# Will this change to a Trainium2 kernel pass its check?

The kernel runs 3 model parts in a row (tinyllama, hgrn, minicpm2) on the 8 cores of one Trainium2 chip. It is written with Tile and Bass and kept as a source tree under src/, which a build step joins into one file. The check builds it, runs it in the instruction-level simulator with the race detector on, and compares the outputs with a reference. The source before the change passes.

## The change

~~~diff
--- a/src/common/boxes.py
+++ b/src/common/boxes.py
@@ -1,23 +1,21 @@
 from src.common.arena import Buf
-from src.common.chunks import COUNT, HALF, HALVES, WIDTH
+from src.common.chunks import COUNT, HALF, WIDTH
 from src.common.types import BF16, CORES, F32, P
 HID_TILES = 8
 PLAN = [
     *[Buf(f"box{c}{i}", (P, CORES * 2 * WIDTH), BF16, "start", "end") for c in range(COUNT) for i in range(2)],
     *[Buf(f"row_box{c}{i}", (CORES, WIDTH), F32, "start", "end") for c in range(COUNT) for i in range(2)],
-    *[Buf(f"y_box{i}", (HALF, CORES, 2 * P), BF16, "start", "end") for i in range(HALVES)],
     Buf("hid_box", (P, CORES * HID_TILES * WIDTH), BF16, "start", "end"),
 ]
 class Boxes:
     def __init__(self, arena):
         self.wide = [[arena.take(f"box{c}{i}") for i in range(2)] for c in range(COUNT)]
         self.rows = [[arena.take(f"row_box{c}{i}") for i in range(2)] for c in range(COUNT)]
-        self.y = [arena.take(f"y_box{i}") for i in range(HALVES)]
         self.hid = arena.take("hid_box")
         self.turn, self.row_turn = [0] * COUNT, [0] * COUNT
     def all(self):
         pairs = [box for kind in (self.wide, self.rows) for pair in kind for box in pair]
-        return [box[:] for box in (*pairs, *self.y, self.hid)]
+        return [box[:] for box in (*pairs, self.hid)]
     def next(self, c, width=WIDTH, parts=2):
         box = self.wide[c][self.turn[c] % 2]
         self.turn[c] += 1
@@ -26,6 +24,12 @@
         box = self.rows[c][self.row_turn[c] % 2]
         self.row_turn[c] += 1
         return box[:]
+    def outputs(self):
+        n = CORES * 2 * P
+        flat = [self.hid[0:HALF, i * n : (i + 1) * n] for i in range(CORES * HID_TILES * WIDTH // n)]
+        spare, busy = self.wide[0][(self.turn[0] + 1) % 2], self.wide[1][(self.turn[1] + 1) % 2]
+        flat += [spare[0:HALF, 0:n], busy[0:HALF, n // 2 : n + n // 2]]
+        return [x.rearrange("p (r f) -> p r f", r=CORES) for x in flat]
     def hidden(self, first, tiles):
         lo, n = first * CORES * WIDTH, tiles * CORES * WIDTH
         return self.hid[:, lo : lo + n].rearrange("p (r i t) -> p r i t", r=CORES, i=tiles)
--- a/src/common/outputs.py
+++ b/src/common/outputs.py
@@ -1,16 +1,22 @@
+from src.common.arena import each
 from src.common.chunks import HALF, HALVES, WIDTH
 from src.common.types import BF16, P
-def send(kit, c, y, tok, out):
-    nc = kit.nc
-    ps = kit.bank("tr", [HALF, HALVES, 2, P], dtype=BF16)
-    for i in range(HALVES):
-        for j in range(2):
-            nc.tensor.transpose(ps[:, i, j, :], y[:, j, i * HALF : (i + 1) * HALF], kit.consts.ident[:])
-    nc.scalar.copy(tok[:], ps[:].rearrange("p i j f -> p i (j f)"))
-    owners = out.shape[-1] // (2 * P)
-    for i, got in enumerate(kit.boxes.y):
-        kit.line.gather(got[:], tok[:, i, :], "R p f -> S p R f")
+PLAN = [b for layer in range(2) for b in each(f"y_tok{layer}_", (HALF, HALVES, 2 * P), BF16, "h_close", "m_close")]
+class Outputs:
+    def __init__(self, kit):
+        self.kit, self.places = kit, kit.boxes.outputs()
+    def turn(self, layer, c, y):
+        nc = self.kit.nc
+        tok = self.kit.take(f"y_tok{layer}_{c}")
+        ps = self.kit.bank("tr", [HALF, HALVES, 2, P], dtype=BF16)
+        for i in range(HALVES):
+            for j in range(2):
+                nc.tensor.transpose(ps[:, i, j, :], y[:, j, i * HALF : (i + 1) * HALF], self.kit.consts.ident[:])
+        nc.scalar.copy(tok[:], ps[:].rearrange("p i j f -> p i (j f)"))
+        return tok
+    def store(self, c, i, tok, out):
+        got, owners = self.places.pop(0), out.shape[-1] // (2 * P)
+        self.kit.line.gather(got, tok[:, i, :], "R p f -> S p R f")
         lo = c * WIDTH + i * HALF
-        store = nc.sync.dma_start(out=out[lo : lo + HALF, :].rearrange("p (r f) -> p r f", r=owners), in_=got[:, 0:owners, :])
-    return store
+        self.kit.nc.sync.dma_start(out=out[lo : lo + HALF, :].rearrange("p (r f) -> p r f", r=owners), in_=got[:, 0:owners, :])
 
--- a/src/hgrn/close.py
+++ /dev/null
@@ -1,4 +0,0 @@
-from src.common import outputs
-def store(kit, c):
-    return outputs.send(kit, c, kit.kept["h_y"][c], kit.take(f"h_y_tok{c}"), kit.outs[1])
-
--- a/src/hgrn/enter.py
+++ b/src/hgrn/enter.py
@@ -1,17 +1,21 @@
 from src.common import norms
 from src.common.exchange import ROWS
 from src.common.types import ACT
-def run(kit, c):
+def prepare(kit, c):
     nc = kit.nc
     y = kit.kept["t_y"][c]
-    gy, sq, ss = (kit.take(f"h_{name}{c}") for name in ("gy", "sq0", "ss0"))
+    gy, sq = kit.take(f"h_gy{c}"), kit.take(f"h_sq0{c}")
     nc.scalar.activation(sq[:], y[:], ACT.Square)
     for j in range(2):
         nc.vector.tensor_scalar_mul(gy[:, j, :], y[:, j, :], kit.vectors.col("h_g_a", j))
+    kit.kept["h_ready"] = (gy, sq)
+def send(kit, c):
+    (gy, sq), ss = kit.kept.pop("h_ready"), kit.take(f"h_ss0{c}")
     norms.square_sums(kit, [sq[:, j, :] for j in range(2)], ss[:])
     gy_all, ss_all = kit.boxes.next(c), kit.boxes.next_row(c)
+    kit.line.gather(gy_all, gy[:])
+    landed = kit.line.last
     kit.line.gather(ss_all, ss[:], ROWS)
-    kit.line.gather(gy_all, gy[:])
     kit.kept.setdefault("h_in", []).append((gy_all, ss_all))
-    return kit.line.last
+    return landed
 
--- a/src/hgrn/oproj.py
+++ b/src/hgrn/oproj.py
@@ -13,7 +13,7 @@
     got = kit.boxes.next(c)[0:CT]
     kit.line.gather(got, kit.kept["h_mixT"][c][:])
     kit.kept.setdefault("h_mix_all", []).append(got)
-def run(kit, c, after=None):
+def run(kit, c):
     nc = kit.nc
     w, mix, y = kit.kept["h_w_o"], kit.kept["h_mix_all"][c], kit.kept["t_y"][c]
     t = mix.shape[-1]
@@ -25,10 +25,10 @@
         nc.vector.scalar_tensor_tensor(x1[:, j, :], ps[:, j, :], kit.vectors.col("h_b_o", j), y[:, j, :], ALU.add, ALU.add)
         nc.vector.tensor_scalar_mul(gx[:, j, :], x1[:, j, :], kit.vectors.col("h_g_m", j))
     nc.scalar.activation(sq[:], x1[:], ACT.Square)
+    gx_all, ss_all = kit.boxes.next(c), kit.boxes.next_row(c)
+    kit.line.gather(gx_all, gx[:])
     norms.square_sums(kit, [sq[:, j, :] for j in range(2)], ss[:])
-    gx_all, ss_all = kit.boxes.next(c), kit.boxes.next_row(c)
     kit.line.gather(ss_all, ss[:], ROWS)
-    kit.line.gather(gx_all, gx[:], after=after)
     kit.kept.setdefault("h_x1", []).append(x1)
     kit.kept.setdefault("h_feed", []).append((gx_all, ss_all))
 
--- a/src/hgrn/plan.py
+++ b/src/hgrn/plan.py
@@ -9,24 +9,23 @@
     Buf("h_w_o", (CT, 2 * CORES, OWN), BF16, "t_attend", "h_mix"),
     *weights.bufs("h_w_gate", KT, HID, 1, "t_attend", "h_ffn"),
     *weights.bufs("h_w_up", KT, HID, 1, "t_attend", "h_ffn"),
-    *weights.bufs("h_w_down", CORES * len(HID_TILES), OWN, 1, "h_project", "h_ffn"),
+    *weights.bufs("h_w_down", CORES * len(HID_TILES), OWN, 1, "h_project", "h_close"),
     Buf("h_half_bias", (CT, 2), F32, "start", "h_mix"),
-    *each("h_gy", (P, 2, WIDTH), BF16, "t_ffn1", "h_project"),
-    *each("h_sq0", (P, 2, WIDTH), BF16, "t_ffn1", "h_project"),
-    *each("h_ss0", (1, WIDTH), F32, "t_ffn1", "h_project"),
+    *each("h_gy", (P, 2, WIDTH), BF16, "t_ffn1", "h_mix"),
+    *each("h_sq0", (P, 2, WIDTH), BF16, "t_ffn1", "h_mix"),
+    *each("h_ss0", (1, WIDTH), F32, "t_ffn1", "h_mix"),
     *each("h_rstd0_col", (HALF, HALVES), F32, "h_project", "h_mix"),
     *each("h_rstd0", (P, WIDTH), F32, "h_project", "h_mix"),
     *[Buf(f"h_{name}{m}", (CT, 3 if name == "pre" else 1, WIDTH), F32, "h_project", "h_mix") for m in range(2) for name in SCRATCH],
     *[b for m in range(2) for b in each(f"h_trail{m}_", (CT, 1, WIDTH), F32, "h_project", "h_mix")],
     *each("h_mixT", (CT, 2, WIDTH), BF16, "h_project", "h_mix"),
     *each("h_x1", (P, 2, WIDTH), F32, "h_mix", "h_close"),
-    *each("h_sq", (P, 2, WIDTH), BF16, "h_mix", "h_mix"),
+    *each("h_sq", (P, 2, WIDTH), BF16, "h_mix", "h_ffn"),
     *each("h_gx", (P, 2, WIDTH), BF16, "h_mix", "h_ffn"),
     *each("h_ss", (1, WIDTH), F32, "h_mix", "h_ffn"),
     *each("h_rstd_col", (HALF, HALVES), F32, "h_ffn", "h_ffn"),
     *each("h_rstd", (P, WIDTH), F32, "h_ffn", "h_ffn"),
-    *each("h_hid", (P, len(HID_TILES), WIDTH), BF16, "h_ffn", "h_ffn"),
-    *each("h_y", (P, 2, WIDTH), BF16, "h_ffn", "m_ffn"),
-    *each("h_y_tok", (HALF, HALVES, OWN), BF16, "m_attend", "m_ffn"),
+    *each("h_hid", (P, len(HID_TILES), WIDTH), BF16, "h_ffn", "h_close"),
+    *each("h_y", (P, 2, WIDTH), BF16, "h_ffn", "m_close"),
 ]
 
--- a/src/hgrn/project.py
+++ b/src/hgrn/project.py
@@ -16,17 +16,20 @@
     rstd, mixT = kit.take(f"h_rstd0{c}"), kit.take(f"h_mixT{c}")
     factors = norms.Factors(kit, ss_all[0:OWNERS, :], kit.take(f"h_rstd0_col{c}"), rstd, D)
     kit.kept.setdefault("h_mixT", []).append(mixT)
-    return [lambda m=m: tile(kit, c, m, gy_all, factors, mixT) for m in range(2)]
-def tile(kit, c, m, gy_all, factors, mixT):
+    banks = {}
+    out = []
+    for m in range(2):
+        out += [lambda m=m, i=i: group(kit, m, i, gy_all, factors, banks) for i in (2, 1, 0)]
+        out.append(lambda m=m: scan(kit, c, m, [banks.pop((m, i)) for i in range(3)], rstd, mixT))
+    return out
+def group(kit, m, i, gy_all, factors, banks):
     w = kit.kept["h_w_yuf"]
-    ps = [kit.bank("acc", [CT, mixT.shape[-1]]) for _ in range(3)]
-    if m == 0:
+    if m == 0 and i == 2:
         factors.sums()
-    for i in (2, 1, 0):
-        accumulate(kit.nc, ps[i][:], [(w.at(k, i * CH + m * CT, CT), gy_all[:, k // 2, k % 2, :]) for k in range(KT)])
-        if m == 0 and i == 2:
-            factors.spread()
-    scan(kit, c, m, ps, factors.out, mixT)
+    ps = banks[m, i] = kit.bank("acc", [CT, factors.out.shape[-1]])
+    accumulate(kit.nc, ps[:], [(w.at(k, i * CH + m * CT, CT), gy_all[:, k // 2, k % 2, :]) for k in range(KT)])
+    if m == 0 and i == 2:
+        factors.spread()
 def scan(kit, c, m, ps, rstd, mixT):
     nc = kit.nc
     pre, side, keep, lose, feed = (kit.arena.again(f"h_{name}{m}") for name in ("pre", "side", "keep", "lose", "feed"))
--- a/src/minicpm2/attention.py
+++ b/src/minicpm2/attention.py
@@ -1,7 +1,7 @@
 from src.common import softmax
 from src.common.types import BF16, P
 from src.minicpm2.config import E, G, HEADS, PAIRS, PAST, POS_TILES
-def run(kit):
+def scores(kit):
     nc = kit.nc
     qb, kT = kit.kept.pop("m_qb"), kit.kept.pop("m_kT")
     s = kit.bank("wide", [HEADS, 1024])
@@ -17,9 +17,10 @@
         nc.tensor.transpose(ps[:, slot, :], p[:, j * P : (j + 1) * P], kit.consts.ident[0:HEADS, 0:HEADS])
     nc.vector.tensor_copy(pT[:, 0 : POS_TILES + 1, :], ps[:])
     nc.vector.tensor_mul(diag[:, 0, :], kit.consts.ident[0:HEADS, 0:HEADS], p[:, PAST : PAST + 1].to_broadcast([HEADS, HEADS]))
-    mix(kit, pT, diag)
-def mix(kit, pT, diag):
+    kit.kept["m_weights"] = (pT, diag)
+def mix(kit):
     nc = kit.nc
+    pT, diag = kit.kept.pop("m_weights")
     values = kit.kept["m_v_sb"][:].rearrange("p b n -> p (b n)")
     ps = kit.bank("acc", [P, 3, HEADS])
     nc.tensor.matmul(ps[:, 0:2, :], kit.kept["m_v_rep"][:], diag[:], start=True, stop=False)
--- a/src/minicpm2/oproj.py
+++ b/src/minicpm2/oproj.py
@@ -6,7 +6,7 @@
 def loads(kit):
     kit.kept["m_w_o"] = w = kit.take("m_w_o")
     return [whole(w, kit.ins["minicpm2_w_o"].rearrange("(g e) n -> e g n", e=E))]
-def run(kit, after=None):
+def run(kit):
     nc = kit.nc
     w, mix, part, got = kit.kept.pop("m_w_o"), kit.take("m_mix"), kit.take("m_part"), kit.boxes.next(COUNT - 1, B, KT)
     one = kit.bank("acc", [E, B * G])
@@ -16,7 +16,7 @@
     for m in range(KT):
         accumulate(nc, ps[:, m, :], [(w[:, g, m * P : (m + 1) * P], mix[:, :, g]) for g in range(G)])
     nc.scalar.copy(part[:], ps[:])
-    kit.line.gather(got, part[:], after=after)
+    kit.line.gather(got, part[:])
     kit.kept["m_x1"] = x1 = kit.take("m_x1")
     add_parts(kit, got, kit.kept["m_x"], x1[:])
 def add_parts(kit, got, x, out):
--- a/src/minicpm2/plan.py
+++ b/src/minicpm2/plan.py
@@ -17,7 +17,7 @@
     Buf("m_rot", (P, P), BF16, "start", "m_qkv"),
     Buf("m_pick", (P, E), BF16, "start", "m_mix"),
     Buf("m_spread", (B, HEADS), BF16, "start", "m_attend"),
-    Buf("m_qb", (P, (PAIRS + 1) * HEADS), BF16, "h_close", "m_attend"),
+    Buf("m_qb", (P, (PAIRS + 1) * HEADS), BF16, "h_ffn", "m_attend"),
     Buf("m_sq", (P, KT, B), BF16, "m_qkv", "m_ffn"),
     Buf("m_xg", (P, KT, B), F32, "m_qkv", "m_qkv"),
     Buf("m_h", (P, KT, B), BF16, "m_qkv", "m_qkv"),
@@ -30,7 +30,7 @@
     Buf("m_top", (HEADS, 1), F32, "m_attend", "m_attend"),
     Buf("m_sum", (HEADS, 1), F32, "m_attend", "m_attend"),
     Buf("m_pT", (P, POS_TILES + 3, HEADS), BF16, "m_attend", "m_attend"),
-    Buf("m_diag", (HEADS, 2, HEADS), BF16, "h_close", "m_attend"),
+    Buf("m_diag", (HEADS, 2, HEADS), BF16, "h_ffn", "m_attend"),
     Buf("m_halves", (P, HEADS), BF16, "m_attend", "m_mix"),
     Buf("m_mix", (E, B, G), BF16, "m_mix", "m_mix"),
     Buf("m_part", (P, KT, B), BF16, "m_mix", "m_ffn"),
--- a/src/schedule.py
+++ b/src/schedule.py
@@ -1,13 +1,13 @@
-from src.common import boxes, consts, steps, workspace
+from src.common import boxes, consts, outputs, steps, workspace
 from src.common.arena import Arena
 from src.common.banks import Banks
 from src.common.chunks import COUNT
 from src.common.evac import Evac
 from src.common.exchange import Line
 from src.common.kit import Kit
+from src.common.outputs import Outputs
 from src.common.stream import Stream
 from src.common.types import PE
-from src.hgrn import close as h_close
 from src.hgrn import enter as h_enter
 from src.hgrn import ffn as h_ffn
 from src.hgrn import oproj as h_oproj
@@ -23,7 +23,6 @@
 from src.minicpm2 import qkv as m_qkv
 from src.minicpm2 import setup as m_setup
 from src.tinyllama import attention as t_attention
-from src.tinyllama import close as t_close
 from src.tinyllama import embed as t_embed
 from src.tinyllama import ffn as t_ffn
 from src.tinyllama import oproj as t_oproj
@@ -31,7 +30,7 @@
 from src.tinyllama import qkv as t_qkv
 from src.tinyllama import vectors as t_vectors
 def run(tc, ins, outs):
-    plan = [*consts.PLAN, *workspace.PLAN, *boxes.PLAN, *t_plan.PLAN, *h_plan.PLAN, *m_plan.PLAN]
+    plan = [*consts.PLAN, *workspace.PLAN, *boxes.PLAN, *outputs.PLAN, *t_plan.PLAN, *h_plan.PLAN, *m_plan.PLAN]
     with tc.sbuf_pool(name="arena", bufs=1) as sbuf, tc.psum_pool(name="banks", bufs=1) as psum:
         arena = Arena(sbuf, plan)
         mail = boxes.Boxes(arena)
@@ -71,46 +70,54 @@
     for c in range(COUNT):
         mark = t_oproj.run(kit, c)
     push(late[6:] + t_ffn.down_loads(kit), after=mark)
-    steps.run(t_ffn.gate_up(kit, 0).wave_steps(4))
-    second = t_ffn.gate_up(kit, 1)
-    tail = second.steps()
-    steps.run(tail[:1])
+    wave = t_ffn.gate_up(kit, 0).wave_steps(4)
+    steps.run(wave[:1])
     push(h_project.loads(kit) + h_oproj.loads(kit) + h_ffn.loads(kit))
-    steps.run(t_ffn.down(kit, 0))
-    second.hold = h_enter.run(kit, 0)
-    steps.run(tail[1:])
-    push(m_cache.key_loads(kit))
-    steps.run(t_ffn.down(kit, 1))
+    steps.run(wave[1:])
 def second_layer(kit):
     push = kit.stream.push
-    push(h_ffn.down_loads(kit))
+    ahead = t_ffn.gate_up(kit, 1)
+    tail = ahead.steps()
+    steps.run(tail[:1])
+    steps.run(t_ffn.down(kit, 0))
+    h_enter.prepare(kit, 0)
+    steps.run(tail[1:2])
+    ahead.hold = h_enter.send(kit, 0)
+    steps.run(tail[2:])
+    push(h_ffn.down_loads(kit) + m_cache.key_loads(kit) + m_qkv.loads(kit))
     steps.run(h_project.steps(kit, 0))
     h_oproj.send(kit, 0)
-    h_enter.run(kit, 1)
-    stored = t_close.store(kit, 0)
-    h_oproj.run(kit, 0, after=stored)
+    steps.run(t_ffn.down(kit, 1))
+    h_enter.prepare(kit, 1)
+    h_oproj.run(kit, 0)
+    h_enter.send(kit, 1)
+    m_cache.turn_keys(kit, Evac(kit.nc), range(0, 4))
     steps.run(h_project.steps(kit, 1))
     h_oproj.send(kit, 1)
-    push(m_qkv.loads(kit) + m_cache.value_loads(kit))
-    steps.run(h_ffn.gate_up(kit, 0).steps())
-    stored = t_close.store(kit, 1)
-    h_oproj.run(kit, 1)
-    m_cache.turn_keys(kit, Evac(kit.nc))
+    push(m_cache.value_loads(kit))
     m_setup.blanks(kit)
     m_qkv.double(kit)
-    second = h_ffn.gate_up(kit, 1)
-    second.hold = stored
-    steps.run(second.steps())
+    steps.run(h_ffn.gate_up(kit, 0).steps())
+    h_oproj.run(kit, 1)
     steps.run(h_ffn.down(kit, 0))
+    m_cache.turn_keys(kit, Evac(kit.nc), range(4, 12))
+    steps.run(h_ffn.gate_up(kit, 1).steps())
+    push(m_oproj.loads(kit) + m_ffn.loads(kit))
     steps.run(h_ffn.down(kit, 1))
-    push(m_oproj.loads(kit) + m_ffn.loads(kit))
 def third_layer(kit):
     m_qkv.enter(kit)
+    done = Outputs(kit)
+    toks = [[done.turn(layer, c, kit.kept[name][c]) for c in range(COUNT)] for layer, name in enumerate(("t_y", "h_y"))]
     m_qkv.run(kit)
-    m_attention.run(kit)
-    stored = h_close.store(kit, 0)
-    m_oproj.run(kit, after=stored)
+    m_attention.scores(kit)
+    for c in range(COUNT):
+        for i in range(2):
+            done.store(c, i, toks[0][c], kit.outs[0])
+    m_attention.mix(kit)
+    m_oproj.run(kit)
+    for c in range(COUNT):
+        for i in range(2):
+            done.store(c, i, toks[1][c], kit.outs[1])
     m_ffn.run(kit)
-    h_close.store(kit, 1)
     m_close.run(kit)
 
--- a/src/tinyllama/close.py
+++ /dev/null
@@ -1,4 +0,0 @@
-from src.common import outputs
-def store(kit, c):
-    return outputs.send(kit, c, kit.kept["t_y"][c], kit.take(f"t_y_tok{c}"), kit.outs[0])
-
--- a/src/tinyllama/oproj.py
+++ b/src/tinyllama/oproj.py
@@ -29,10 +29,10 @@
     nc.scalar.activation(sq[:], ps[:], ACT.Square)
     for j in range(2):
         nc.vector.tensor_scalar_mul(gx[:, j, :], ps[:, j, :], kit.vectors.col("t_g_m", j))
+    gx_all, ss_all = kit.boxes.next(c), kit.boxes.next_row(c)
+    kit.line.gather(gx_all, gx[:])
     norms.square_sums(kit, [sq[:, j, :] for j in range(2)], ss[:])
-    gx_all, ss_all = kit.boxes.next(c), kit.boxes.next_row(c)
     kit.line.gather(ss_all, ss[:], ROWS)
-    kit.line.gather(gx_all, gx[:])
     kit.kept.setdefault("t_x1", []).append(x1)
     kit.kept.setdefault("t_feed", []).append((gx_all, ss_all))
     return first
--- a/src/tinyllama/plan.py
+++ b/src/tinyllama/plan.py
@@ -35,9 +35,8 @@
     *each("t_rstd", (P, WIDTH), F32, "t_ffn", "t_ffn1"),
     *weights.bufs("t_w_gate", KT, HID, GU_PARTS, "start", "t_ffn1"),
     *weights.bufs("t_w_up", KT, HID, GU_PARTS, "start", "t_ffn1"),
-    *weights.bufs("t_w_down", CORES * len(HID_TILES), OWN, 2, "start", "t_ffn1"),
-    *each("t_hid", (P, len(HID_TILES), WIDTH), BF16, "t_ffn", "t_ffn1"),
-    *each("t_y", (P, 2, WIDTH), BF16, "t_ffn1", "h_mix"),
-    *each("t_y_tok", (HALF, HALVES, OWN), BF16, "h_project", "h_mix"),
+    *weights.bufs("t_w_down", CORES * len(HID_TILES), OWN, 2, "start", "h_project"),
+    *each("t_hid", (P, len(HID_TILES), WIDTH), BF16, "t_ffn", "h_project"),
+    *each("t_y", (P, 2, WIDTH), BF16, "t_ffn", "m_close"),
 ]
 
~~~

## Review

The diff moves the last phases of many tiles, for example h_gy to h_mix, t_y to m_close and h_w_down to h_close, and adds y_tok tiles. src/common/arena.py is imported by src/common/boxes.py in the diff. How does Arena place a Buf from its first and last phase, and when does it let bytes be shared?

~~~text
$ cat -n src/common/arena.py | sed -n '1,80p'
1	from dataclasses import dataclass
2	from concourse import mybir
3	from src.common.chunks import COUNT
4	from src.common.epochs import INDEX
5	ALIGN = 64
6	LIMIT = 207 * 1024
7	@dataclass(frozen=True)
8	class Buf:
9	    name: str
10	    shape: tuple
11	    dtype: object
12	    born: str
13	    dies: str
14	    @property
15	    def bytes(self):
16	        n = mybir.dt.size(self.dtype)
17	        for extent in self.shape[1:]:
18	            n *= extent
19	        return -(-n // ALIGN) * ALIGN
20	    def meets(self, other):
21	        return INDEX[self.born] <= INDEX[other.dies] and INDEX[other.born] <= INDEX[self.dies]
22	def each(name, shape, dtype, born, dies):
23	    return [Buf(f"{name}{c}", shape, dtype, born, dies) for c in range(COUNT)]
24	def pack(bufs):
25	    at, placed = {}, []
26	    for b in sorted(bufs, key=lambda b: (INDEX[b.born] - INDEX[b.dies], -b.bytes)):
27	        taken = sorted((at[p.name], at[p.name] + p.bytes) for p in placed if p.meets(b))
28	        spot = 0
29	        for lo, hi in taken:
30	            if spot + b.bytes <= lo:
31	                break
32	            spot = max(spot, hi)
33	        at[b.name] = spot
34	        placed.append(b)
35	    top = max(at[b.name] + b.bytes for b in bufs)
36	    assert top <= LIMIT, f"the plan needs {top} bytes a partition"
37	    return at
38	class Arena:
39	    def __init__(self, pool, bufs):
40	        self.pool, self.bufs, self.at = pool, {b.name: b for b in bufs}, pack(bufs)
41	        assert len(self.bufs) == len(bufs), "two buffers of one name"
42	    def take(self, name):
43	        b = self.bufs.pop(name)
44	        return self.pool.tile(list(b.shape), b.dtype, name=name, offset=self.at[name])
45	    def again(self, name):
46	        b = self.bufs[name]
47	        return self.pool.tile(list(b.shape), b.dtype, name=name, offset=self.at[name])
48	    def take_chunks(self, name, count):
49	        return [self.take(f"{name}{i}") for i in range(count)]
~~~

Arena packs by INDEX of born and dies and lets bytes overlap where two ranges do not meet; take and again pass the offset to pool.tile. The diff names phases h_project, h_mix, h_ffn, h_close, m_attend and m_close. Where is INDEX from src.common.epochs, and which Buf lines carry these phases?

~~~text
$ grep -rnE 'INDEX =|EPOCHS|"start",|"(h_close|h_ffn|h_mix)", "|", "(h_close|h_ffn|h_project|m_qkv)"' src
src/minicpm2/plan.py:8:    *weights.bufs("m_k_sb", B, POS_TILES * E, CACHE_PARTS, "h_project", "h_ffn"),
src/minicpm2/plan.py:9:    Buf("m_v_sb", (P, B, POS_TILES * E), BF16, "h_ffn", "m_attend"),
src/minicpm2/plan.py:10:    Buf("m_kT", (P, PAIRS, ROW), BF16, "h_ffn", "m_attend"),
src/minicpm2/plan.py:11:    Buf("m_w_once", (P, KT, (G + 2) * E), BF16, "h_mix", "h_ffn"),
src/minicpm2/plan.py:12:    Buf("m_w_qkv", (P, KT, QKV), BF16, "h_ffn", "m_qkv"),
src/minicpm2/plan.py:13:    Buf("m_w_o", (E, G, D), BF16, "h_ffn", "m_mix"),
src/minicpm2/plan.py:14:    *weights.bufs("m_w_gate", KT, HID, 1, "h_close", "m_ffn"),
src/minicpm2/plan.py:15:    *weights.bufs("m_w_up", KT, HID, 1, "h_close", "m_ffn"),
src/minicpm2/plan.py:16:    Buf("m_w_down", (P, HID_TILES, D), BF16, "h_close", "m_ffn"),
src/minicpm2/plan.py:17:    Buf("m_rot", (P, P), BF16, "start", "m_qkv"),
src/minicpm2/plan.py:18:    Buf("m_pick", (P, E), BF16, "start", "m_mix"),
src/minicpm2/plan.py:19:    Buf("m_spread", (B, HEADS), BF16, "start", "m_attend"),
src/minicpm2/plan.py:20:    Buf("m_qb", (P, (PAIRS + 1) * HEADS), BF16, "h_close", "m_attend"),
src/minicpm2/plan.py:22:    Buf("m_xg", (P, KT, B), F32, "m_qkv", "m_qkv"),
src/minicpm2/plan.py:23:    Buf("m_h", (P, KT, B), BF16, "m_qkv", "m_qkv"),
src/minicpm2/plan.py:24:    Buf("m_rstd_col", (B, 1), F32, "m_qkv", "m_qkv"),
src/minicpm2/plan.py:25:    Buf("m_rstd", (P, B), F32, "m_qkv", "m_qkv"),
src/minicpm2/plan.py:26:    Buf("m_raw", (P, G + 1, B), BF16, "m_qkv", "m_qkv"),
src/minicpm2/plan.py:33:    Buf("m_diag", (HEADS, 2, HEADS), BF16, "h_close", "m_attend"),
src/common/epochs.py:2:    "start",
src/common/epochs.py:19:INDEX = {name: i for i, name in enumerate(ORDER)}
src/common/consts.py:5:    Buf("ident", (P, P), BF16, "start", "end"),
src/common/consts.py:6:    Buf("ident_f32", (P, P), F32, "start", "end"),
src/common/consts.py:7:    Buf("mask", (P, P), BF16, "start", "t_attend"),
src/common/consts.py:8:    Buf("turn", (P, P), BF16, "start", "m_attend"),
src/common/consts.py:9:    Buf("ones_col", (P, 1), BF16, "start", "end"),
src/common/consts.py:10:    Buf("minus_half", (P, 1), F32, "start", "end"),
src/common/consts.py:11:    Buf("ones_rows", (8, P), F32, "start", "end"),
src/common/consts.py:12:    Buf("vec_rows", (P, P), BF16, "start", "t_qkv"),
src/common/consts.py:13:    Buf("vecs", (P, P), F32, "start", "end"),
src/common/boxes.py:6:    *[Buf(f"box{c}{i}", (P, CORES * 2 * WIDTH), BF16, "start", "end") for c in range(COUNT) for i in range(2)],
src/common/boxes.py:7:    *[Buf(f"row_box{c}{i}", (CORES, WIDTH), F32, "start", "end") for c in range(COUNT) for i in range(2)],
src/common/boxes.py:8:    *[Buf(f"y_box{i}", (HALF, CORES, 2 * P), BF16, "start", "end") for i in range(HALVES)],
src/common/boxes.py:9:    Buf("hid_box", (P, CORES * HID_TILES * WIDTH), BF16, "start", "end"),
src/common/workspace.py:6:    *[Buf(f"glu_both{i}", (P, 2, WIDTH), F32, "start", "end") for i in range(RING)],
src/common/workspace.py:7:    *[Buf(f"glu_act{i}", (P, WIDTH), F32, "start", "end") for i in range(RING)],
src/tinyllama/plan.py:8:    *[Buf(f"t_x{j}", (P, D), BF16, "start", "start") for j in range(TILES)],
src/tinyllama/plan.py:9:    Buf("norm_junk0", (P, D), BF16, "start", "start"),
src/tinyllama/plan.py:10:    Buf("norm_junk1", (P, D), BF16, "start", "start"),
src/tinyllama/plan.py:11:    Buf("t_gain_raw", (P, KT), BF16, "start", "start"),
(68 lines in all)
~~~

The printed part shows src/common/epochs.py:2 opening ORDER with start and line 19 building INDEX; the order itself was not shown. src/minicpm2/plan.py:10 gives m_kT h_ffn to m_attend, untouched by the diff, while the diff calls turn_keys before h_project.steps of chunk 1. What does turn_keys take, read and write?

~~~text
$ cat -n src/minicpm2/cache.py | sed -n '1,60p'
1	from src.common.stream import whole
2	from src.common.types import BF16, P
3	from src.common.weights import Weights
4	from src.minicpm2.config import B, CACHE_PARTS, E, PAIRS, PAST, POS_TILES
5	def source(kit, which):
6	    return kit.ins[f"minicpm2_{which}_past"][:, 0].rearrange("b (p j) e -> p b (j e)", p=P)
7	def key_loads(kit):
8	    kit.kept["m_k_sb"] = w = Weights(kit, "m_k_sb", B, CACHE_PARTS)
9	    return w.loads((0, source(kit, "k")))
10	def value_loads(kit):
11	    kit.kept["m_v_sb"] = tile = kit.take("m_v_sb")
12	    return [whole(tile, source(kit, "v"))]
13	def turn_keys(kit, evac, pairs=range(PAIRS)):
14	    nc = kit.nc
15	    kT = kit.kept.get("m_kT")
16	    if kT is None:
17	        kT = kit.kept["m_kT"] = kit.take("m_kT")
18	    keys = kit.kept["m_k_sb"]
19	    for i in pairs:
20	        ps = kit.bank("tr", [P, POS_TILES, P], dtype=BF16)
21	        for j in range(POS_TILES):
22	            for half in range(2):
23	                nc.tensor.transpose(ps[E * half : E * half + E, j, :], keys.at(2 * i + half, j * E, E), kit.consts.ident[:])
24	        evac.copy(kT[:, i, 0:PAST], ps[:].rearrange("p j n -> p (j n)"))
~~~

The grep showed src/common/epochs.py:2 as the head of the phase list and line 19 as INDEX, without the phases between. The diff's new lifetimes, and those of m_kT at src/minicpm2/plan.py:10, depend on that list. Which phases lie between start and end, in which order, and how many?

~~~text
$ cat -n src/common/epochs.py | sed -n '1,20p'
1	ORDER = (
2	    "start",
3	    "t_qkv",
4	    "t_attend",
5	    "t_mix",
6	    "t_ffn",
7	    "t_ffn1",
8	    "h_project",
9	    "h_mix",
10	    "h_ffn",
11	    "h_close",
12	    "m_qkv",
13	    "m_attend",
14	    "m_mix",
15	    "m_ffn",
16	    "m_close",
17	    "end",
18	)
19	INDEX = {name: i for i, name in enumerate(ORDER)}
~~~

ORDER puts h_project, h_mix, h_ffn, h_close, m_qkv and m_attend in that sequence, and turn_keys at cache.py:15-17 takes m_kT on its first call. The diff puts that call before h_project.steps of chunk 1, whose tiles the diff's src/hgrn/plan.py hunk ends at h_mix. Which HGRN tiles end there, and how large are they?

~~~text
$ cat -n src/hgrn/plan.py | sed -n '1,33p'
1	from src.common import weights
2	from src.common.arena import Buf, each
3	from src.common.chunks import HALF, HALVES, WIDTH
4	from src.common.types import BF16, CORES, F32, P
5	from src.hgrn.config import CH, CT, D, HID, HID_TILES, KT, OWN
6	SCRATCH = ("pre", "side", "keep", "lose", "feed")
7	PLAN = [
8	    *weights.bufs("h_w_yuf", KT, 3 * CH, 1, "t_attend", "h_mix"),
9	    Buf("h_w_o", (CT, 2 * CORES, OWN), BF16, "t_attend", "h_mix"),
10	    *weights.bufs("h_w_gate", KT, HID, 1, "t_attend", "h_ffn"),
11	    *weights.bufs("h_w_up", KT, HID, 1, "t_attend", "h_ffn"),
12	    *weights.bufs("h_w_down", CORES * len(HID_TILES), OWN, 1, "h_project", "h_ffn"),
13	    Buf("h_half_bias", (CT, 2), F32, "start", "h_mix"),
14	    *each("h_gy", (P, 2, WIDTH), BF16, "t_ffn1", "h_project"),
15	    *each("h_sq0", (P, 2, WIDTH), BF16, "t_ffn1", "h_project"),
16	    *each("h_ss0", (1, WIDTH), F32, "t_ffn1", "h_project"),
17	    *each("h_rstd0_col", (HALF, HALVES), F32, "h_project", "h_mix"),
18	    *each("h_rstd0", (P, WIDTH), F32, "h_project", "h_mix"),
19	    *[Buf(f"h_{name}{m}", (CT, 3 if name == "pre" else 1, WIDTH), F32, "h_project", "h_mix") for m in range(2) for name in SCRATCH],
20	    *[b for m in range(2) for b in each(f"h_trail{m}_", (CT, 1, WIDTH), F32, "h_project", "h_mix")],
21	    *each("h_mixT", (CT, 2, WIDTH), BF16, "h_project", "h_mix"),
22	    *each("h_x1", (P, 2, WIDTH), F32, "h_mix", "h_close"),
23	    *each("h_sq", (P, 2, WIDTH), BF16, "h_mix", "h_mix"),
24	    *each("h_gx", (P, 2, WIDTH), BF16, "h_mix", "h_ffn"),
25	    *each("h_ss", (1, WIDTH), F32, "h_mix", "h_ffn"),
26	    *each("h_rstd_col", (HALF, HALVES), F32, "h_ffn", "h_ffn"),
27	    *each("h_rstd", (P, WIDTH), F32, "h_ffn", "h_ffn"),
28	    *each("h_hid", (P, len(HID_TILES), WIDTH), BF16, "h_ffn", "h_ffn"),
29	    *each("h_y", (P, 2, WIDTH), BF16, "h_ffn", "m_ffn"),
30	    *each("h_y_tok", (HALF, HALVES, OWN), BF16, "m_attend", "m_ffn"),
31	]
~~~

Open hazard: m_kT (born h_ffn) may share bytes with tiles ending at h_mix, such as h_w_yuf, h_half_bias, h_rstd0, the pre to feed scratch and h_mixT, per src/hgrn/plan.py:8-21. The new group and scan in the diff's src/hgrn/project.py use some of them. Which are taken or touched per chunk, and by which engines?

~~~text
$ cat -n src/hgrn/project.py | sed -n '1,60p'
1	from src.common import norms
2	from src.common.matmul import accumulate
3	from src.common.types import ACT, ALU
4	from src.common.weights import Weights, rows
5	from src.hgrn.config import CH, CT, D, KT, OWNERS, SHIFT
6	def loads(kit):
7	    kit.kept["h_w_yuf"] = w = Weights(kit, "h_w_yuf", KT, 1)
8	    return w.loads(*[(i * CH, rows(kit.ins[f"hgrn_w_{name}"])) for i, name in enumerate("yuf")])
9	def biases(kit):
10	    half = kit.take("h_half_bias")
11	    c = kit.vectors.at["h_b_f"]
12	    kit.nc.vector.tensor_scalar(half[:], kit.vectors.cols[0:CT, c : c + 2], SHIFT, 0.5, ALU.add, ALU.mult)
13	    kit.kept["h_half_bias"] = half
14	def steps(kit, c):
15	    gy_all, ss_all = kit.kept["h_in"][c]
16	    rstd, mixT = kit.take(f"h_rstd0{c}"), kit.take(f"h_mixT{c}")
17	    factors = norms.Factors(kit, ss_all[0:OWNERS, :], kit.take(f"h_rstd0_col{c}"), rstd, D)
18	    kit.kept.setdefault("h_mixT", []).append(mixT)
19	    return [lambda m=m: tile(kit, c, m, gy_all, factors, mixT) for m in range(2)]
20	def tile(kit, c, m, gy_all, factors, mixT):
21	    w = kit.kept["h_w_yuf"]
22	    ps = [kit.bank("acc", [CT, mixT.shape[-1]]) for _ in range(3)]
23	    if m == 0:
24	        factors.sums()
25	    for i in (2, 1, 0):
26	        accumulate(kit.nc, ps[i][:], [(w.at(k, i * CH + m * CT, CT), gy_all[:, k // 2, k % 2, :]) for k in range(KT)])
27	        if m == 0 and i == 2:
28	            factors.spread()
29	    scan(kit, c, m, ps, factors.out, mixT)
30	def scan(kit, c, m, ps, rstd, mixT):
31	    nc = kit.nc
32	    pre, side, keep, lose, feed = (kit.arena.again(f"h_{name}{m}") for name in ("pre", "side", "keep", "lose", "feed"))
33	    trail = kit.take(f"h_trail{m}_{c}")
34	    for i in range(3):
35	        nc.vector.tensor_mul(pre[:, i, :], ps[i][:], rstd[0:CT])
36	    nc.scalar.activation(side[:, 0], pre[:, 0, :], ACT.Silu)
37	    nc.scalar.activation(keep[:, 0], pre[:, 2, :], ACT.Tanh, bias=kit.kept["h_half_bias"][:, m : m + 1], scale=0.5)
38	    nc.vector.tensor_scalar(lose[:, 0], keep[:, 0], -0.5, 0.5, ALU.mult, ALU.add)
39	    nc.vector.tensor_scalar(keep[:, 0], keep[:, 0], 0.5, 0.5, ALU.mult, ALU.add)
40	    nc.vector.scalar_tensor_tensor(feed[:, 0], pre[:, 1, :], kit.vectors.col("h_b_u", m, CT), lose[:, 0], ALU.add, ALU.mult)
41	    before = kit.kept.get(f"h_state{m}")
42	    start = 0.0 if before is None else before[:, 0, -1:]
43	    nc.vector.tensor_tensor_scan(trail[:, 0], keep[:, 0], feed[:, 0], start, ALU.mult, ALU.add)
44	    kit.kept[f"h_state{m}"] = trail
45	    nc.vector.tensor_mul(mixT[:, m, :], trail[:, 0], side[:, 0])
~~~

scan reads the chunk 0 trail as before at src/hgrn/project.py:41-43, takes pre to feed anew with again at line 32, and reads h_half_bias at line 37; under the diff, chunk 1 does so after m_kT is taken. What does the library do when a tile is placed on bytes of an earlier, still-used tile?

~~~text
$ grep -rnE 'overlap|released|def tile\(|deadlock|[Cc]ycle' lib/concourse
(library or docs, not printed)
~~~

The printed matches under lib/concourse were mostly about hardware timing, with a deadlock callback in tile_scheduler_rust.pyi:110-118, so the rule for tiles placed on the same bytes was not shown. The arena passes offset to pool.tile at arena.py:44. Do the docs state what a tile with an offset waits for, and how deadlock is reported?

~~~text
$ grep -rnE 'offset=|[Dd]eadlock|TileReleased|release[sd]? .*(tile|slot)|overlapping.*tile|tile.*overlap' docs
(library or docs, not printed)
~~~

The docs matches name programming-models/02-tile.md: lines 48-62 treat tiles placed with offset, line 206 a deadlock at compile in a manual_schedule region, when an instruction on an engine kept in written order needs a slot that nothing but a later one on that engine frees. What exactly must the first write of m_kT wait for, and what becomes of a read of an older tile after it?

~~~text
$ cat -n docs/trainium-docs/programming-models/02-tile.md | sed -n '44,68p'
(library or docs, not printed)
~~~

02-tile.md says of tiles placed with offset that a first write waits for the last use of the tiles already written on those bytes, so a shared byte between m_kT and a tile used by chunk 1 could close a circle. Whether bytes are shared turns on sizes in arena.pack. What are PAIRS, ROW, WIDTH, CT, HID and the other constants, and what does weights.bufs build?

~~~text
$ grep -rnE '^(COUNT|HALF|HALVES|WIDTH|PAST|ROW|PAIRS|CT|CH|HID|HID_TILES|KT|D|OWN|P|CORES|[A-Z, ]*(P|D|E|G|HID|CORES|PAST|ROW|OWN|WIDTH|POS_TILES|CACHE_PARTS|GU_PARTS|QKV|RING|B|TILES)[A-Z, ]*) =|def bufs|return .*Buf\(' src
src/minicpm2/config.py:2:B = 24
src/minicpm2/config.py:3:PAIRS = 12
src/minicpm2/config.py:4:D = 1536
src/minicpm2/config.py:5:KT = 12
src/minicpm2/config.py:6:G = 3
src/minicpm2/config.py:7:E = 64
src/minicpm2/config.py:8:PAST = 640
src/minicpm2/config.py:9:POS_TILES = 5
src/minicpm2/config.py:10:CACHE_PARTS = 4
src/minicpm2/config.py:11:HEADS = B * G
src/minicpm2/config.py:12:HID = 480
src/minicpm2/config.py:13:HID_TILES = 4
src/minicpm2/config.py:14:SCALE = 0.125
src/minicpm2/config.py:15:DEPTH = 0.194
src/minicpm2/config.py:16:OWNERS = 6
src/minicpm2/config.py:17:SHARDS = {
src/minicpm2/plan.py:5:ROW = PAST + 1
src/minicpm2/plan.py:6:QKV = G * 2 * E + 2 * E + E
src/minicpm2/plan.py:7:PLAN = [
src/minicpm2/ffn.py:8:SKIP = (HID_TILES - 1) * P - STARTS[-1]
src/common/arena.py:5:ALIGN = 64
src/common/arena.py:23:    return [Buf(f"{name}{c}", shape, dtype, born, dies) for c in range(COUNT)]
src/common/banks.py:3:RINGS = {"acc": (0, 1, 2, 3, 4, 5), "wide": (0, 2, 4), "tr": (6, 7)}
src/common/stream.py:3:RING = 24
src/common/epochs.py:1:ORDER = (
src/common/epochs.py:19:INDEX = {name: i for i, name in enumerate(ORDER)}
src/common/consts.py:3:MASKED = -1.0e30
src/common/consts.py:4:PLAN = [
src/common/chunks.py:1:TOKENS = 384
src/common/chunks.py:2:COUNT = 2
src/common/chunks.py:3:WIDTH = TOKENS // COUNT
src/common/chunks.py:4:HALF = 96
src/common/chunks.py:5:HALVES = WIDTH // HALF
src/common/weights.py:8:def bufs(name, k, n, parts, born, dies, p=P):
src/common/weights.py:9:    return [Buf(f"{name}.{i}", (p, b - a, n), BF16, born, dies) for i, (a, b) in enumerate(part_sizes(k, parts))]
src/common/boxes.py:4:HID_TILES = 8
src/common/boxes.py:5:PLAN = [
src/common/exchange.py:3:CHIP = [list(range(CORES))]
src/common/exchange.py:4:MOVES = 48
src/common/exchange.py:5:SPREAD = "R p j t -> S p R j t"
(74 lines in all)
~~~

WIDTH is 192, PAIRS 12 and ROW 641, so m_kT needs 12*641*2 = 15384 bytes, 15424 after alignment; the two halves of turn_keys cover all pairs. HGRN and TinyLlama sizes were not among the printed lines. Which sizes and which long-lived Bufs decide where pack puts m_kT and what lies beneath it?

~~~text
$ grep -rnE '^(OWN|HID|HID_TILES|CH|CT|GU_PARTS|RING|KT|D|TILES) =|"start", "(t_ffn|t_ffn1|h_mix|m_ffn|m_close)"|"(t_mix|t_ffn|t_ffn1|h_ffn|h_close)", "(h_project|h_mix|m_[a-z]+)"|"(t_qkv|t_attend)", "(t_ffn1|h_[a-z]+|m_[a-z]+)"' src
src/minicpm2/config.py:4:D = 1536
src/minicpm2/config.py:5:KT = 12
src/minicpm2/config.py:12:HID = 480
src/minicpm2/config.py:13:HID_TILES = 4
src/minicpm2/plan.py:9:    Buf("m_v_sb", (P, B, POS_TILES * E), BF16, "h_ffn", "m_attend"),
src/minicpm2/plan.py:10:    Buf("m_kT", (P, PAIRS, ROW), BF16, "h_ffn", "m_attend"),
src/minicpm2/plan.py:12:    Buf("m_w_qkv", (P, KT, QKV), BF16, "h_ffn", "m_qkv"),
src/minicpm2/plan.py:13:    Buf("m_w_o", (E, G, D), BF16, "h_ffn", "m_mix"),
src/minicpm2/plan.py:14:    *weights.bufs("m_w_gate", KT, HID, 1, "h_close", "m_ffn"),
src/minicpm2/plan.py:15:    *weights.bufs("m_w_up", KT, HID, 1, "h_close", "m_ffn"),
src/minicpm2/plan.py:16:    Buf("m_w_down", (P, HID_TILES, D), BF16, "h_close", "m_ffn"),
src/minicpm2/plan.py:20:    Buf("m_qb", (P, (PAIRS + 1) * HEADS), BF16, "h_close", "m_attend"),
src/minicpm2/plan.py:33:    Buf("m_diag", (HEADS, 2, HEADS), BF16, "h_close", "m_attend"),
src/common/stream.py:3:RING = 24
src/common/boxes.py:4:HID_TILES = 8
src/common/workspace.py:4:RING = 2
src/tinyllama/config.py:2:D = 2048
src/tinyllama/config.py:3:KT = 16
src/tinyllama/config.py:6:HID = 704
src/tinyllama/config.py:7:OWN = 256
src/tinyllama/config.py:8:HID_TILES = ((0, 128), (128, 128), (256, 128), (384, 128), (512, 128), (640, 64))
src/tinyllama/config.py:9:TILES = 3
src/tinyllama/config.py:11:GU_PARTS = 4
src/tinyllama/plan.py:30:    *each("t_x1", (P, 2, WIDTH), F32, "t_mix", "h_project"),
src/tinyllama/plan.py:36:    *weights.bufs("t_w_gate", KT, HID, GU_PARTS, "start", "t_ffn1"),
src/tinyllama/plan.py:37:    *weights.bufs("t_w_up", KT, HID, GU_PARTS, "start", "t_ffn1"),
src/tinyllama/plan.py:38:    *weights.bufs("t_w_down", CORES * len(HID_TILES), OWN, 2, "start", "t_ffn1"),
src/tinyllama/plan.py:40:    *each("t_y", (P, 2, WIDTH), BF16, "t_ffn1", "h_mix"),
src/hgrn/config.py:2:D = 1536
src/hgrn/config.py:3:KT = 12
src/hgrn/config.py:5:OWN = 256
src/hgrn/config.py:6:CH = 192
src/hgrn/config.py:7:CT = 96
src/hgrn/config.py:8:HID = 512
src/hgrn/config.py:9:HID_TILES = tuple((i * 128, 128) for i in range(4))
src/hgrn/plan.py:8:    *weights.bufs("h_w_yuf", KT, 3 * CH, 1, "t_attend", "h_mix"),
src/hgrn/plan.py:9:    Buf("h_w_o", (CT, 2 * CORES, OWN), BF16, "t_attend", "h_mix"),
src/hgrn/plan.py:10:    *weights.bufs("h_w_gate", KT, HID, 1, "t_attend", "h_ffn"),
src/hgrn/plan.py:11:    *weights.bufs("h_w_up", KT, HID, 1, "t_attend", "h_ffn"),
src/hgrn/plan.py:13:    Buf("h_half_bias", (CT, 2), F32, "start", "h_mix"),
(44 lines in all)
~~~

Sizes settle most of the packing: h_w_down 8*4*256*2 = 16384, m_kT 15424, and the 12800-byte gap left beside m_w_o is too small for m_kT, so it likely lies over t_w_gate and t_w_up bytes. The grep of src/tinyllama/plan.py was partial. Which other tiles there reach h_project, and do early ones threaten LIMIT?

~~~text
$ cat -n src/tinyllama/plan.py | sed -n '1,44p'
1	from src.common import weights
2	from src.common.arena import Buf, each
3	from src.common.chunks import HALF, HALVES, TOKENS, WIDTH
4	from src.common.types import BF16, CORES, F32, P
5	from src.tinyllama.config import D, E, GU_PARTS, HEADS, HID, HID_TILES, KT, OWN, TILES
6	QKV = HEADS * E + 3 * E
7	PLAN = [
8	    *[Buf(f"t_x{j}", (P, D), BF16, "start", "start") for j in range(TILES)],
9	    Buf("norm_junk0", (P, D), BF16, "start", "start"),
10	    Buf("norm_junk1", (P, D), BF16, "start", "start"),
11	    Buf("t_gain_raw", (P, KT), BF16, "start", "start"),
12	    Buf("t_gain", (P, KT), F32, "start", "start"),
13	    Buf("t_fac", (P, TILES), F32, "start", "t_qkv"),
14	    Buf("t_hT", (P, KT, TOKENS), BF16, "start", "t_qkv"),
15	    *weights.bufs("t_w_qkv", KT, QKV, 1, "start", "t_qkv"),
16	    Buf("t_cos_tok", (P, TILES, 4, 32), BF16, "start", "t_qkv"),
17	    Buf("t_sin_tok", (P, TILES, 4, 32), BF16, "start", "t_qkv"),
18	    *[Buf(f"t_{name}", (P, TOKENS), BF16, "start", "t_qkv") for name in ("cos", "sin")],
19	    *[Buf(f"t_rstd_{name}", (P, TOKENS), F32, "t_qkv", "t_qkv") for name in "kq"],
20	    *[Buf(f"t_raw{m}", (P, TOKENS), BF16, "t_qkv", "t_qkv") for m in range(3)],
21	    *[Buf(f"t_tmp{m}", (P, TOKENS), BF16, "t_qkv", "t_qkv") for m in range(3)],
22	    *[Buf(name, (P, TOKENS), BF16, "t_qkv", "t_attend") for name in ("t_q0", "t_q1", "t_k")],
23	    Buf("t_v", (P, TILES, E), BF16, "t_qkv", "t_attend"),
24	    *[Buf(f"t_p{j}", (P, HEADS, (j + 1) * P), BF16, "t_attend", "t_attend") for j in range(TILES)],
25	    *[Buf(f"t_pT{j}", (P, j + 1, HEADS, P), BF16, "t_attend", "t_attend") for j in range(TILES)],
26	    *[Buf(f"t_{name}{j}", (P, HEADS), F32, "t_attend", "t_attend") for j in range(TILES) for name in ("top", "sum")],
27	    *each("t_mixT", (P, 2, WIDTH), BF16, "t_attend", "t_mix"),
28	    *weights.bufs("t_w_o", KT, OWN, 1, "start", "t_mix"),
29	    Buf("t_x_own", (HALF, TOKENS // HALF, OWN), BF16, "start", "t_mix"),
30	    *each("t_x1", (P, 2, WIDTH), F32, "t_mix", "h_project"),
31	    *each("t_sq", (P, 2, WIDTH), BF16, "t_mix", "t_mix"),
32	    *each("t_gx", (P, 2, WIDTH), BF16, "t_mix", "t_ffn"),
33	    *each("t_ss", (1, WIDTH), F32, "t_mix", "t_ffn"),
34	    *each("t_rstd_col", (HALF, HALVES), F32, "t_ffn", "t_ffn1"),
35	    *each("t_rstd", (P, WIDTH), F32, "t_ffn", "t_ffn1"),
36	    *weights.bufs("t_w_gate", KT, HID, GU_PARTS, "start", "t_ffn1"),
37	    *weights.bufs("t_w_up", KT, HID, GU_PARTS, "start", "t_ffn1"),
38	    *weights.bufs("t_w_down", CORES * len(HID_TILES), OWN, 2, "start", "t_ffn1"),
39	    *each("t_hid", (P, len(HID_TILES), WIDTH), BF16, "t_ffn", "t_ffn1"),
40	    *each("t_y", (P, 2, WIDTH), BF16, "t_ffn1", "h_mix"),
41	    *each("t_y_tok", (HALF, HALVES, OWN), BF16, "h_project", "h_mix"),
42	]
~~~

src/tinyllama/plan.py shows that of its tiles, with the diff applied, t_x1, t_hid, t_w_down and t_y reach h_project; those and the gate and up weights do not keep chunk 1 scratch off the bytes of m_kT. The plan likely stays just under LIMIT. Is the result a circle of waits between m_kT and scan?

## Verdict

1. The change calls turn_keys for pairs 0 to 3 before h_project.steps of chunk 1. cache.py:15-17 takes m_kT there and line 24 writes it. plan.py:10 still starts m_kT at h_ffn.
2. Before, both chunks of scan preceded turn_keys, so tiles ending at h_mix were finished.
3. arena.py:20-34 lets m_kT share bytes with them. Above the long-lived tiles, with CORES likely 8: t_w_down and the h gate and up weights take 4*12288 = 49152; h_w_yuf 13824 and h_w_o 8192 reach 71168; h_w_down 16384 reaches 87552. m_w_o (9216) over h_w_yuf leaves 12800, too little for m_kT (15424), so it takes 87552 to 102976. Tiles of h_project to h_mix do not meet it: both pre (2304 each), two rstd0, eight scratch and four trail tiles (768 each) sum to 15360, and fit inside.
4. 02-tile.md:48, on tiles placed with offset: a first write waits for the last use of the tiles already written on those bytes. The m_kT write waits for chunk 0's trail, last read by chunk 1's scan (project.py:41-43). That scan needs new pre, keep and feed tiles (line 32), whose first writes wait for the last use of m_kT, in scores. The circle holds in any engine order.
5. Memory: the top is likely just below LIMIT. The reuse of boxes in Outputs, the remote readers, the moved holds and PSUM order were not read and stay open; they weigh less. Result: deadlock.

Forecast: deadlock.

## The check

~~~text
tile_stack_tinyllama_hgrn_minicpm2.py: 46 modules, 1415 lines
E   concourse.bass_interp.DeadlockException: Deadlock detected!
E   Tile m_w_gate.0_2398 (needed by I-3144, InstRemoteWaitInc from src/common/stream.py:24) is waiting for a slot of tag 'offset=79040 bytes=11520 bufs=1 align_bytes=32' of pool 'arena' (bufs=1); live tiles on the bytes of that tag's free slots: h_w_gate.0_853.
E   Tile m_w_up.0_2399 (needed by I-3149, InstRemoteWaitInc from src/common/stream.py:24) is waiting for a slot of tag 'offset=90560 bytes=11520 bufs=1 align_bytes=32' of pool 'arena' (bufs=1); live tiles on the bytes of that tag's free slots: h_w_gate.0_853, h_w_up.0_854.
E   Tile m_w_o_2397 (needed by I-3139, InstRemoteWaitInc from src/common/stream.py:24) is waiting for a slot of tag 'offset=110336 bytes=9216 bufs=1 align_bytes=32' of pool 'arena' (bufs=1); live tiles on the bytes of that tag's free slots: h_w_yuf.0_851.
E   Tile m_qb_1904 (needed by I-1905, InstMemset from src/minicpm2/setup.py:19) is waiting for a slot of tag 'offset=119552 bytes=1888 bufs=1 align_bytes=32' of pool 'arena' (bufs=1); live tiles on the bytes of that tag's free slots: h_w_yuf.0_851.
E   Tile m_diag_1906 (needed by I-1907, InstMemset from src/minicpm2/setup.py:19) is waiting for a slot of tag 'offset=121472 bytes=288 bufs=1 align_bytes=32' of pool 'arena' (bufs=1); live tiles on the bytes of that tag's free slots: h_w_yuf.0_851.
E   Tile m_kT_1726 (needed by I-1738, InstTensorCopy from src/common/evac.py:8) is waiting for a slot of tag 'offset=148736 bytes=15392 bufs=1 align_bytes=32' of pool 'arena' (bufs=1); live tiles on the bytes of that tag's free slots: h_trail0_0_1495, h_trail1_0_1550.
E   Tile tr85_1751 (needed by I-1752, InstMatmult from src/minicpm2/cache.py:23) is waiting for a slot of tag 'offset=14336 bytes=2048 bufs=1 align_bytes=32' of pool 'banks' (bufs=1); all of that tag's slots are held by tr83_1727.
E   If the tiles on a line above must be live at the same time, raise bufs= for their tag or give some of them another tag.
E   If tiles on the same bytes must be live at the same time, give one of them other bytes, for example with offset= or a larger ring window.
Core 0 deadlocked waiting for tile slot m_w_gate.0_2398 (space=SB, bytes=1474560, tag=Some("offset=79040 bytes=11520 bufs=1 align_bytes=32_arena_95")) in I-3144
Core 0 deadlocked waiting for tile slot m_w_up.0_2399 (space=SB, bytes=1474560, tag=Some("offset=90560 bytes=11520 bufs=1 align_bytes=32_arena_95")) in I-3149
Core 0 deadlocked waiting for tile slot m_w_o_2397 (space=SB, bytes=1179648, tag=Some("offset=110336 bytes=9216 bufs=1 align_bytes=32_arena_95")) in I-3139
Core 0 deadlocked waiting for tile slot m_qb_1904 (space=SB, bytes=241664, tag=Some("offset=119552 bytes=1888 bufs=1 align_bytes=32_arena_95")) in I-1905
Core 0 deadlocked waiting for tile slot m_diag_1906 (space=SB, bytes=36864, tag=Some("offset=121472 bytes=288 bufs=1 align_bytes=32_arena_95")) in I-1907
Core 0 deadlocked waiting for tile slot m_kT_1726 (space=SB, bytes=1970176, tag=Some("offset=148736 bytes=15392 bufs=1 align_bytes=32_arena_95")) in I-1738
Core 0 deadlocked waiting for tile slot tr85_1751 (space=PSUM, bytes=262144, tag=Some("offset=14336 bytes=2048 bufs=1 align_bytes=32_banks_98")) in I-1752
Core 0 deadlocked waiting for tile slot m_kT_1726 (space=SB, bytes=1970176, tag=Some("offset=148736 bytes=15392 bufs=1 align_bytes=32_arena_95")) in I-1750
(cores stuck: [0]; every core's waits and its program are in check.log)
1 failed
~~~

## Finding the cause

The message shows one side of the circle: m_kT at 148736 waits for h_trail0_0 and h_trail1_0. Born at h_mix, m_kT would likely fall on t_w_down bytes and push m_qb over h_w_o, whose last reader now follows blanks. Which engines write m_qb, m_diag and the other early tiles?

~~~text
$ grep -rnE 'def |take\(|memset|nc\.[a-z]+\.' src/minicpm2/setup.py
3:def vectors(kit):
8:def matrices(kit):
10:    rot, pick, spread = kit.take("m_rot"), kit.take("m_pick"), kit.take("m_spread")
11:    nc.vector.tensor_scalar_mul(rot[:], ident[:], kit.vectors.col("m_cos"))
12:    nc.vector.scalar_tensor_tensor(rot[:], kit.consts.turn[:], kit.vectors.col("m_sin"), rot[:], ALU.mult, ALU.add)
13:    nc.vector.tensor_add(pick[:], ident[:, 0:E], ident[:, E : 2 * E])
14:    nc.vector.tensor_copy(spread[:].rearrange("b (c g) -> b c g", g=G), ident[0:B, 0:B].unsqueeze(2).to_broadcast([B, B, G]))
16:def blanks(kit):
18:        tile = kit.kept[name] = kit.take(name)
19:        kit.nc.gpsimd.memset(tile[:], 0.0)
~~~

An earlier birth of m_kT can move tiles that pack places after it, so the takes between turn_keys and h_oproj.run of chunk 1 matter. The diff's schedule hunk gives their order. How does src/hgrn/oproj.py read h_w_o, and what else does it take there?

~~~text
$ cat -n src/hgrn/oproj.py | sed -n '1,40p'
1	from src.common import norms
2	from src.common.exchange import ROWS
3	from src.common.matmul import accumulate
4	from src.common.stream import Load
5	from src.common.types import ACT, ALU, CORES, P
6	from src.common.weights import rows
7	from src.hgrn.config import CT, D, OWN
8	def loads(kit):
9	    kit.kept["h_w_o"] = w = kit.take("h_w_o")
10	    src = kit.ins["hgrn_w_o"][:, kit.own_clipped(OWN, D)]
11	    return [Load(w, ((w[:], rows(src, CT)),), own=True)]
12	def send(kit, c):
13	    got = kit.boxes.next(c)[0:CT]
14	    kit.line.gather(got, kit.kept["h_mixT"][c][:])
15	    kit.kept.setdefault("h_mix_all", []).append(got)
16	def run(kit, c):
17	    nc = kit.nc
18	    w, mix, y = kit.kept["h_w_o"], kit.kept["h_mix_all"][c], kit.kept["t_y"][c]
19	    t = mix.shape[-1]
20	    ps = kit.bank("acc", [P, 2, t])
21	    x1, sq, gx, ss = (kit.take(f"h_{name}{c}") for name in ("x1", "sq", "gx", "ss"))
22	    for j in range(2):
23	        accumulate(nc, ps[:, j, :], [(w[:, 2 * r + i, j * P : (j + 1) * P], mix[:, r, i, :]) for r in range(CORES) for i in range(2)])
24	    for j in range(2):
25	        nc.vector.scalar_tensor_tensor(x1[:, j, :], ps[:, j, :], kit.vectors.col("h_b_o", j), y[:, j, :], ALU.add, ALU.add)
26	        nc.vector.tensor_scalar_mul(gx[:, j, :], x1[:, j, :], kit.vectors.col("h_g_m", j))
27	    nc.scalar.activation(sq[:], x1[:], ACT.Square)
28	    gx_all, ss_all = kit.boxes.next(c), kit.boxes.next_row(c)
29	    kit.line.gather(gx_all, gx[:])
30	    norms.square_sums(kit, [sq[:, j, :] for j in range(2)], ss[:])
31	    kit.line.gather(ss_all, ss[:], ROWS)
32	    kit.kept.setdefault("h_x1", []).append(x1)
33	    kit.kept.setdefault("h_feed", []).append((gx_all, ss_all))
~~~

setup.py:18-19 shows gpsimd clearing the early tiles, and src/hgrn/oproj.py:18-23 shows run reading h_w_o late, so a new birth for m_kT would likely push m_qb or h_hid onto h_w_o and open another circle. Does calling turn_keys after the chunk 1 scan and send break this circle?

The message names m_kT at offset 148736, needed by the copy at evac.py:8, waiting while h_trail0_0 and h_trail1_0 are live on its bytes. The change put turn_keys for pairs 0 to 3 before h_project.steps of chunk 1, and cache.py:15-17 takes m_kT there. Its plan line starts at h_ffn, so pack lets it lie on scan tiles that end at h_mix. The chunk 0 trails have their last use in chunk 1's scan, which reads them as its start state. That scan takes new scratch tiles with arena.again on the bytes of m_kT, and their first writes would wait for the last use of m_kT in attention. Each side waits for the other. The other tiles listed likely queue behind this circle.

~~~diff
--- a/src/schedule.py
+++ b/src/schedule.py
@@ -91,9 +91,9 @@
     h_enter.prepare(kit, 1)
     h_oproj.run(kit, 0)
     h_enter.send(kit, 1)
-    m_cache.turn_keys(kit, Evac(kit.nc), range(0, 4))
     steps.run(h_project.steps(kit, 1))
     h_oproj.send(kit, 1)
+    m_cache.turn_keys(kit, Evac(kit.nc), range(0, 4))
     push(m_cache.value_loads(kit))
     m_setup.blanks(kit)
     m_qkv.double(kit)
~~~

The build likely orders all tiles, since both scans are finished in written order when m_kT is taken and the plan keeps its offsets. The run then likely passes; what remains uncertain is the reuse of box memory by Outputs, which was not read.

~~~text
tile_stack_tinyllama_hgrn_minicpm2.py: 46 modules, 1415 lines
E   concourse.bass_interp.WorkerRaceCondition: Worker process crashed during simulation: 1 (exit code 1), 2 (exit code 1), 3 (exit code 1), 4 (exit code 1), 5 (exit code 1), 7 (exit code 1), 8 (exit code 1)
E   Worker 1 raised bass_rust.RaceCondition: Multi-core race on hid_box_108: prior op issued by core 0, current op issued by core 4 (detected on core 0)
E   WRITE(hid_box_108) without proper synchronization with prior op READ(hid_box_108) which is core 0 PE instruction #1075, but this WRITE is only synchronized with core 0 PE instructions through #973.
E   Prior Instruction I-1120 :  PE Matmult out=[dt.float32@acc64_1102_set+192:[[384, 128], [1, 192]]] in=[dt.bfloat16@hid_box_108_set+4608:[[12288, 128], [1, 192]], dt.bfloat16@t_w_down.1_757_set+128:[[6144, 128], [1, 128]]] start_tensor_calc=False stop_tensor_calc=False tile_size=(128, 128) tile_position=(0, 0) ldweights=False  layer=timed_kernel
E   Current Instruction I-1243 :  PL RemoteDMABroadcastHostgenTriggerAnt wait:S[DVE_88]>=113 out=[dt.bfloat16@hid_box_108_set:[[12288, 128], [1152, 8], [1, 384]]] in=[dt.bfloat16@t_hid1_1051_set:[[1152, 128], [1, 384]]] contiguous_bytes=768 remote_sem=134 remote_sem_name=collective_9_88 local_sem_update=SyncUpdate(sync_type='semaphore', id=196, ant_name='DMAHOSTGEN2_88', update_mode='sem-add-imm', update_value=16, update_reg=None) src_stride_d=0 src_stride_i=262144 src_stride_j=0 dst_stride_s=2304 dst_stride_i=262144 dst_stride_j=0 dim_i=128 dim_j=1 dst_shared=False cce=0 cce_dtype=0 replica_group_size=8 port_peer_only=False  layer=timed_kernel
E   Prior READ AP: PhysicalAccessPattern(ap=[[12288, 128], [1, 192]], offset=4608, dtype=dt.bfloat16, dynamic_ap_info=None, memref='hid_box_108', memsetref='hid_box_108_set', shape_register=None, bass_ap=None)
E   Current WRITE AP: PhysicalAccessPattern(ap=[[12288, 128], [1, 384]], offset=4608, dtype=dt.bfloat16, dynamic_ap_info=None, memref='hid_box_108', memsetref='hid_box_108_set', shape_register=None, bass_ap=None)
E   Shadow view of prior READ:996
E   Shadow view of current WRITE:919
E   Prior Instruction Traceback:
E     File "test_sim_stack_tinyllama_hgrn_minicpm2.py", line 1161, in test_tile_stack_tinyllama_hgrn_minicpm2
E       _rtest()
E     File "test_sim_stack_tinyllama_hgrn_minicpm2.py", line 867, in test_tile_stack_tinyllama_hgrn_minicpm2
E       _ret = tile_stack_tinyllama_hgrn_minicpm2_kernel(tc, ins, outs)
E     File "src/main.py:8, in tile_stack_tinyllama_hgrn_minicpm2_kernel
E       schedule__run(tc, ins, outs)
E     File "src/schedule.py:41, in schedule__run
E       schedule__second_layer(kit)
E     File "src/schedule.py:82, in schedule__second_layer
E       common_steps__run(tinyllama_ffn__down(kit, 0))
E     File "src/common/steps.py:3, in common_steps__run
E       step()
E     File "src/common/glu.py:50, in <lambda>
E       return [*[lambda i=i: self.pair(i) for i in pairs], self.leave]
E     File "src/common/glu.py:61, in pair
E       nc.tensor.matmul(self.ps[:, j, :], lhsT, self.box[0:m, r, i, :], start=begin, stop=end, skip_group_check=True)
E   Current Instruction Traceback:
E     File "test_sim_stack_tinyllama_hgrn_minicpm2.py", line 1161, in test_tile_stack_tinyllama_hgrn_minicpm2
E       _rtest()
E     File "test_sim_stack_tinyllama_hgrn_minicpm2.py", line 867, in test_tile_stack_tinyllama_hgrn_minicpm2
E       _ret = tile_stack_tinyllama_hgrn_minicpm2_kernel(tc, ins, outs)
E     File "src/main.py:8, in tile_stack_tinyllama_hgrn_minicpm2_kernel
E       schedule__run(tc, ins, outs)
E     File "src/schedule.py:41, in schedule__run
E       schedule__second_layer(kit)
E     File "src/schedule.py:84, in schedule__second_layer
E       common_steps__run(tail[1:2])
E     File "src/common/steps.py:3, in common_steps__run
E       step()
E     File "src/common/glu.py:9, in <lambda>
...
E       trigger = self.tc.nc.gpsimd.remote_dma_broadcast_einops(
E     File "concourse/bass.py", line 830, in remote_dma_broadcast_einops
E   (The other workers' errors are in this exception's `raised`, and on stderr.)
1 failed
~~~

The circle is gone: the build ordered the tiles and the run started. Core 4's gather of t_hid1 into hid_box, from tail[1:2] at schedule.py:84, races with core 0's read in t_ffn.down of chunk 0. The diff sets ahead.hold after tail[1:2]. Where does glu.py read hold, and which step sends what?

~~~text
$ cat -n src/common/glu.py | sed -n '1,75p'
1	from src.common import norms
2	from src.common.matmul import accumulate
3	from src.common.types import ACT, P
4	class GateUp:
5	    def __init__(self, kit, feed, weights, tiles, factors, hid, box):
6	        self.kit, self.feed, self.weights, self.tiles, self.factors, self.hid = kit, feed, weights, tiles, factors, hid
7	        self.box, self.hold = box, None
8	    def steps(self):
9	        return [lambda i=i: self.tile(i) for i in range(len(self.tiles))]
10	    def wave_steps(self, parts):
11	        return [*[lambda n=n: self.wave(n, parts) for n in range(parts)], self.settle]
12	    def wave(self, n, parts):
13	        nc, t = self.kit.nc, self.hid.shape[-1]
14	        if n == 0:
15	            self.banks = [self.kit.bank("acc", [P, 2, t]) for _ in self.tiles]
16	            self.factors.sums()
17	        lo, hi = len(self.feed) * n // parts, len(self.feed) * (n + 1) // parts
18	        for ps, (first, m) in zip(self.banks, self.tiles):
19	            for at, (k, rows, x) in enumerate(self.feed[lo:hi], lo):
20	                for half, w in enumerate(self.weights):
21	                    nc.tensor.matmul(ps[0:m, half, :], w.at(k, first, m, rows), x, start=at == half == 0, stop=at == len(self.feed) - 1, skip_group_check=True)
22	        if n == 0:
23	            self.factors.spread()
24	    def settle(self):
25	        for i, ps in enumerate(self.banks):
26	            self.leave(i, ps)
27	    def tile(self, i):
28	        nc, (lo, m), t = self.kit.nc, self.tiles[i], self.hid.shape[-1]
29	        if i == 0:
30	            self.factors.sums()
31	        ps = self.kit.bank("acc", [P, 2, t])
32	        for half, w in enumerate(self.weights):
33	            accumulate(nc, ps[0:m, half, :], [(w.at(k, lo, m, rows), x) for k, rows, x in self.feed])
34	        if i == 0:
35	            self.factors.spread()
36	        self.leave(i, ps)
37	    def leave(self, i, ps):
38	        nc, m, t = self.kit.nc, self.tiles[i][1], self.hid.shape[-1]
39	        both, act = self.kit.glu_work(i)
40	        nc.vector.tensor_mul(both[0:m], ps[0:m], self.factors.out[0:m].unsqueeze(1).to_broadcast([m, 2, t]))
41	        nc.scalar.activation(act[0:m], both[0:m, 0, :], ACT.Silu)
42	        nc.vector.tensor_mul(self.hid[0:m, i, :], act[0:m], both[0:m, 1, :])
43	        if i % 2:
44	            self.kit.line.gather(self.box[:, :, i - 1 : i + 1, :], self.hid[:, i - 1 : i + 1, :], after=self.hold)
45	class Down:
46	    def __init__(self, kit, box, w_down, tiles, x1, out):
47	        self.kit, self.box, self.w, self.tiles, self.x1, self.out = kit, box, w_down, tiles, x1, out
48	    def steps(self):
49	        pairs = range(0, len(self.tiles), 2)
50	        return [*[lambda i=i: self.pair(i) for i in pairs], self.leave]
51	    def pair(self, first):
52	        nc, t, last = self.kit.nc, self.out.shape[-1], len(self.tiles)
53	        if first == 0:
54	            self.ps = self.kit.bank("acc", [P, 2, t])
55	        for r in range(self.box.shape[1]):
56	            for i in range(first, min(first + 2, last)):
57	                m = self.tiles[i][1]
58	                for j in range(2):
59	                    begin, end = first == r == i == j == 0, r == self.box.shape[1] - 1 and i == last - 1
60	                    lhsT = self.w.at(r * last + i, j * P, P, m)
61	                    nc.tensor.matmul(self.ps[:, j, :], lhsT, self.box[0:m, r, i, :], start=begin, stop=end, skip_group_check=True)
62	    def leave(self):
63	        self.kit.nc.vector.tensor_add(self.out, self.ps[:], self.x1)
~~~

glu.py:37-44 sends at each odd tile with after=self.hold, so tail[1:2], which is tile 1, sends while hold is still None. The race follows from that order. src/common/exchange.py defines the line. What does gather do with after, and what does line.last name, if gy is sent earlier?

~~~text
$ cat -n src/common/exchange.py | sed -n '1,60p'
1	from src.common.stream import SYNC
2	from src.common.types import CORES
3	CHIP = [list(range(CORES))]
4	MOVES = 48
5	SPREAD = "R p j t -> S p R j t"
6	ROWS = "R p t -> S (R p) t"
7	class Line:
8	    def __init__(self, tc, boxes):
9	        self.tc = tc
10	        with tc.collective(replica_groups=CHIP, shared_outs=boxes, sems=MOVES, stream="line") as self.cc:
11	            self.cc.wait_entry_barrier(synchronizes=boxes)
12	            self.free = list(self.cc.sems)
13	    def gather(self, dst, src, pattern=SPREAD, after=None):
14	        sem = self.free.pop(0)
15	        inc = self.cc.remote_dma_broadcast_einops(dst, src, remote_sem=sem, repeat=pattern)
16	        if after is not None:
17	            self.tc.add_manual_dep(self.cc.last_trigger.ins, after.ins.name, SYNC, reason="the receivers' buffer is free by then")
18	        self.last = self.cc.wait_inc(sem, inc, acquire=[dst])
~~~

The hold set in schedule.py is the value that send returns, the landing of gy. Both chunks of the GLU need their place in hid_box, and other senders may share it. Which lines hand out hidden boxes, next boxes and holds in the whole of src?

~~~text
$ grep -rnE 'boxes\.(hidden|next|outputs)|\.hold|after=|line\.last|def (gate_up|down)' src
src/minicpm2/ffn.py:42:def down(kit, w_down, hid):
src/minicpm2/ffn.py:44:    last, got = kit.take("m_last"), kit.boxes.next(0, B, KT)
src/minicpm2/qkv.py:23:    x = kit.boxes.next(COUNT - 1, B)
src/minicpm2/oproj.py:11:    w, mix, part, got = kit.kept.pop("m_w_o"), kit.take("m_mix"), kit.take("m_part"), kit.boxes.next(COUNT - 1, B, KT)
src/schedule.py:72:    push(late[6:] + t_ffn.down_loads(kit), after=mark)
src/schedule.py:85:    ahead.hold = h_enter.send(kit, 0)
src/common/outputs.py:7:        self.kit, self.places = kit, kit.boxes.outputs()
src/common/stream.py:14:    def push(self, loads, after=None):
src/common/exchange.py:13:    def gather(self, dst, src, pattern=SPREAD, after=None):
src/common/glu.py:7:        self.box, self.hold = box, None
src/common/glu.py:44:            self.kit.line.gather(self.box[:, :, i - 1 : i + 1, :], self.hid[:, i - 1 : i + 1, :], after=self.hold)
src/tinyllama/ffn.py:9:def down_loads(kit):
src/tinyllama/ffn.py:18:def gate_up(kit, c):
src/tinyllama/ffn.py:27:    return kit.boxes.hidden(0, len(HID_TILES))
src/tinyllama/ffn.py:28:def down(kit, c):
src/tinyllama/oproj.py:15:    got = kit.boxes.next(c)
src/tinyllama/oproj.py:32:    gx_all, ss_all = kit.boxes.next(c), kit.boxes.next_row(c)
src/hgrn/enter.py:15:    gy_all, ss_all = kit.boxes.next(c), kit.boxes.next_row(c)
src/hgrn/enter.py:17:    landed = kit.line.last
src/hgrn/ffn.py:9:def down_loads(kit):
src/hgrn/ffn.py:13:def gate_up(kit, c):
src/hgrn/ffn.py:20:    return kit.boxes.hidden(c * len(HID_TILES), len(HID_TILES))
src/hgrn/ffn.py:21:def down(kit, c):
src/hgrn/oproj.py:13:    got = kit.boxes.next(c)[0:CT]
src/hgrn/oproj.py:28:    gx_all, ss_all = kit.boxes.next(c), kit.boxes.next_row(c)
~~~

exchange.py:16-18 ties a trigger to after and keeps the wait_inc as last; hidden(0, 6) in tinyllama/ffn.py:27 is the only place both TinyLlama chunks name there. So for a send with hold None, exchange.py:16-17 adds no dependency. Do the other workers in check.log report this same write against down of chunk 0, or another tile too?

~~~text
$ grep -rnE 'race on|without proper synchronization|src/schedule.py:[0-9]+, in schedule__(second|third)_layer' check.log
31:bass_rust.RaceCondition: Multi-core race on hid_box_108: prior op issued by core 0, current op issued by core 4 (detected on core 0)
105:bass_rust.RaceCondition: Multi-core race on hid_box_108: prior op issued by core 4, current op issued by core 0 (detected on core 4)
179:bass_rust.RaceCondition: Multi-core race on hid_box_108: prior op issued by core 3, current op issued by core 0 (detected on core 3)
253:bass_rust.RaceCondition: Multi-core race on hid_box_108: prior op issued by core 2, current op issued by core 0 (detected on core 2)
327:bass_rust.RaceCondition: Multi-core race on hid_box_108: prior op issued by core 7, current op issued by core 0 (detected on core 7)
401:bass_rust.RaceCondition: Multi-core race on hid_box_108: prior op issued by core 6, current op issued by core 0 (detected on core 6)
475:bass_rust.RaceCondition: Multi-core race on hid_box_108: prior op issued by core 1, current op issued by core 0 (detected on core 1)
548:E   Worker 1 raised bass_rust.RaceCondition: Multi-core race on hid_box_108: prior op issued by core 0, current op issued by core 4 (detected on core 0)
549:E   WRITE(hid_box_108) without proper synchronization with prior op READ(hid_box_108) which is core 0 PE instruction #1075, but this WRITE is only synchronized with core 0 PE instructions through #973.
569:E     File "src/schedule.py:82, in schedule__second_layer
588:E     File "src/schedule.py:84, in schedule__second_layer
~~~

Each race line printed from check.log names hid_box and no other tile. The schedule lines are printed for Worker 1's report alone: a read from schedule.py:82 and a write from schedule.py:84. The write is the send at tile 1 of ahead, made before hold is set. Does setting hold before tile 1 order every chunk 1 send behind the peers' down of chunk 0?

The message names hid_box: core 4's gather of t_hid1 from tail[1:2] (schedule.py:84) writes the part that core 0's t_ffn.down of chunk 0 (line 82) still reads. Both TinyLlama chunks use hidden(0, 6), tinyllama/ffn.py:27. GateUp.leave sends after each odd tile with after=self.hold (glu.py:43-44), so tile 1 sends the first pair. The change runs tail[1:2] before it sets ahead.hold, so hold is still None and exchange.py:16-17 adds no dependency. Before the change, hold was set ahead of tail[1:]. The arrival of gy from each peer shows that its down of chunk 0 is finished, because gy is computed from t_y; the later pairs already wait for it.

~~~diff
--- a/src/schedule.py
+++ b/src/schedule.py
@@ -81,9 +81,8 @@
     steps.run(tail[:1])
     steps.run(t_ffn.down(kit, 0))
     h_enter.prepare(kit, 0)
-    steps.run(tail[1:2])
     ahead.hold = h_enter.send(kit, 0)
-    steps.run(tail[2:])
+    steps.run(tail[1:])
     push(h_ffn.down_loads(kit) + m_cache.key_loads(kit) + m_qkv.loads(kit))
     steps.run(h_project.steps(kit, 0))
     h_oproj.send(kit, 0)
~~~

The race on hid_box between the chunk 1 sends and down of chunk 0 should be gone, since every odd tile now sends with hold set. The check likely passes; the boxes reused by Outputs remain the part that was not read and could still race.

~~~text
tile_stack_tinyllama_hgrn_minicpm2.py: 46 modules, 1414 lines
Relative error of output 0 in the simulator: 4.725e-03
Relative error of output 1 in the simulator: 6.317e-03
Relative error of output 2 in the simulator: 6.108e-03
1 passed
~~~

The fix was run again with one part left out at a time (lines of the changed kernel):
- src/schedule.py:84: needed; without it: E   concourse.bass_interp.WorkerRaceCondition: Worker process crashed during simulation: 1 (exit code 1), 2 (exit code 1), 3 (exit code 1), 4 (exit code 1), 5 (exit code 1), 6 (exit code 1), 7 (exit c
- src/schedule.py:86: needed; without it: E   AssertionError: relative error 2.785493e-01 > 2e-2 in output 0
- src/schedule.py:94: needed; without it: E   concourse.bass_interp.DeadlockException: Deadlock detected!
- src/schedule.py:97: needed; without it: E   concourse.bass_interp.WorkerFailure: Worker process crashed during simulation: 1 (exit code 1), 2 (exit code 1), 3 (exit code 1), 4 (exit code 1), 5 (exit code 1), 6 (exit code 1), 7 (exit code 1)

## Why

The changed src/schedule.py called turn_keys before h_project.steps of chunk 1, and the build deadlocked: m_kT waited for h_trail0_0 and h_trail1_0, which chunk 1's scan had yet to read. What held that scan is not isolated: the message prints tr85 waiting for tr83; scratch on m_kT's bytes is inferred from arena.py. With the call behind the scan the build went through; with line 94 left in it deadlocked again. Then hid_box raced: tail[1:2] sent t_hid1 while hold was None; setting hold first passed, leaving line 84 in raced again.

The verdict was right; the first try slipped in naming only Outputs' boxes as uncertain, while tile 1 still went out without hold.

In these runs m_kT taken after both scans and hold set before TinyLlama's chunk 1 tile 1 sent held; either order reversed failed.

Read before the verdict: src/common/arena.py:1-80, src/minicpm2/cache.py:1-60, src/common/epochs.py:1-20, src/hgrn/plan.py:1-33, src/hgrn/project.py:1-60, docs/trainium-docs/programming-models/02-tile.md:44-68, src/tinyllama/plan.py:1-44.
